# Will this change to a Trainium2 kernel pass its check?

The kernel runs 3 model parts in a row (eva02, sana, gemma270) on the 8 cores of one Trainium2 chip. It is written with Tile and Bass and kept as a source tree under src/, which a build step joins into one file. The check builds it, runs it in the instruction-level simulator with the race detector on, and compares the outputs with a reference. The source before the change passes.

## The change

~~~diff
--- a/src/eva02/attention.py
+++ b/src/eva02/attention.py
@@ -2,11 +2,16 @@
 from src.eva02.mixing import Mixing
 from src.eva02.project import K, Q, V, Projections
 from src.eva02.scores import Maxima
+from src.eva02.tables import table
 from src.gemma270 import cache
 def run(env, s, t):
     pr, mx, mix = Projections(env, s, t), Maxima(env, s, t), Mixing(env, s, t)
     warm = lambda bank, n: spin(env.nc, s, env.arena, bank, env.consts.ident, t["raw"][:, K, 0:512], n, [])
     pr.finish((K, 0))
+    table(env, s, t, 0)
+    trig = table(env, s, t, 1)
+    s.dve.wait(s.dve, trig)
+    s.pool.wait(s.dve, trig)
     pr.finish((Q, 0))
     pr.turn((K, 0))
     pr.finish((K, 1))
@@ -20,6 +25,7 @@
     mx.unit(0, 0, 0, [pr.read[K, 1]])
     pr.finish((V, 0), range(5, 8))
     mx.unit(1, 0, 1, [pr.read[V, 0], pr.read[Q, 0]])
+    s.pe.wait(s.dve, trig)
     pr.matmuls((Q, 1), range(4))
     mx.unit(2, 0, 0)
     pr.finish((Q, 1), range(4, 8))
@@ -62,6 +68,6 @@
     for i in range(2):
         s.hold_all([mix.s_read[i][0], (s.pe, s.pe.n)], env.arena.pairs[i])
     mix.divide(1, 3, end, on_act=True)
-    names = ("a0", "a1", "a2", "a3", "b0", "b1", "b2", "b3", "w_gain", "bias", "raw", "trig", "turn_a", "turn_b", "qk", "val", "probs", "m_row", "max_part", "max_neg", "max_t", "recip", "mix")
+    names = ("expand", "a0", "a1", "a2", "a3", "b0", "b1", "b2", "b3", "w_gain", "bias", "raw", "trig", "turn_a", "turn_b", "qk", "val", "probs", "m_row", "max_part", "max_neg", "max_t", "recip", "mix")
     s.uses(*(t[n] for n in names), env.consts.half, env.consts.first)
 
--- a/src/eva02/own_norm.py
+++ b/src/eva02/own_norm.py
@@ -66,12 +66,10 @@
     turn(3)
     warm(5)
     gains(env, s, t)
-    done = biases(env, s, t)
-    table(env, s, t, 0)
-    table(env, s, t, 1)
+    biases(env, s, t)
     nc.scalar.preload_act_table_set("natural_log_exp_and_others")
-    spin(nc, s, ar, 6, c.ident, t["expand"][:, 0, 0:512], 2, [(s.dve, done)])
-    s.uses(t["m_row"], t["x4"], t["xh"], t["x_own"], t["w_gain"], t["bias"], env.rows.tile, t["angles"], t["expand"], t["trig"], ar.pairs[3], ar.pairs[2])
+    s.uses(t["m_row"], t["x4"], t["xh"], t["x_own"], t["w_gain"], t["bias"], env.rows.tile, t["angles"], ar.pairs[3])
+    s.hold(s.pool, env.expanded, t["expand"])
 def biases(env, s, t):
     nc, ar, v, w = env.nc, env.arena, env.vec_n, env.stream.peek(0)
     s.dve.wait(s.dve, v.ready)
@@ -100,11 +98,4 @@
     for i in range(2):
         for h in range(2):
             env.expanded = s.pool.sig(nc.gpsimd.tensor_copy(ex[:, i, :, h], t["angles"][:, i].unsqueeze(3).to_broadcast([128, 8, 32, 2])))
-def table(env, s, t, i):
-    nc, ar, c = env.nc, env.arena, env.consts
-    s.pe.wait(s.pool, env.expanded)
-    for k in range(8):
-        v = nc.tensor.transpose(ar.bank16(4 + i)[:, k * 128:k * 128 + 128], t["expand"][:, i, k * 128:k * 128 + 128], c.ident)
-    s.dve.wait(s.pe, s.pe.sig(v))
-    s.dve.sig(nc.vector.tensor_copy(t["trig"][:, i], ar.bank16(4 + i)))
 
--- /dev/null
+++ b/src/eva02/tables.py
@@ -0,0 +1,7 @@
+def table(env, s, t, i):
+    nc, ar, c = env.nc, env.arena, env.consts
+    for k in range(8):
+        v = nc.tensor.transpose(ar.bank16(4 + i)[:, k * 128:k * 128 + 128], t["expand"][:, i, k * 128:k * 128 + 128], c.ident)
+    s.dve.wait(s.pe, s.pe.sig(v))
+    return s.dve.sig(nc.vector.tensor_copy(t["trig"][:, i], ar.bank16(4 + i)))
+
~~~

## Review

The diff drops the PE wait on env.expanded from table and moves both table calls into attention.run after pr.finish((K, 0)). Starting from the names in the diff, this asks where expanded, the expand and trig tiles, table and bank16 are set, read or waited for in src/.

~~~text
$ grep -rnE 'expanded|"expand"|"trig"|\btable\(|bank16\(|import table' src
src/common/turn.py:14:            v = nc.tensor.transpose(self.arena.bank16(bank)[0:p, j * 128:j * 128 + 128], src, self.ident)
src/common/turn.py:19:            ps = self.arena.bank16(bank)[0:src.shape[-1], j * 128:j * 128 + 128]
src/common/arena.py:25:    def bank16(self, i):
src/common/vectors.py:27:        ps = self.arena.bank16(bank)[:, 0:self.n]
src/common/env.py:20:        self.expanded = self.h2 = self.normed = None
src/gemma270/hand.py:8:        v = nc.tensor.transpose(ar.bank16(bank)[:, k * 128:k * 128 + 128], t["y1"][:, k * 128:k * 128 + 128], env.consts.ident)
src/gemma270/hand.py:10:    src = ar.bank16(bank)[:, 0:640].rearrange("p (k t) -> p k t", k=5)[:, :, 112:128].rearrange("p k (s b) -> p s k b", b=2)
src/gemma270/mlp.py:62:        x = nc.tensor.transpose(ar.bank16(5)[0:16, k * 128:k * 128 + 128], t["out_T"][:, k, :], env.consts.ident)
src/gemma270/mlp.py:64:    s.dve.sig(nc.vector.tensor_copy(t["out_g"][0:16, :], ar.bank16(5)[0:16, 0:640]))
src/gemma270/cache.py:22:                v = nc.tensor.transpose(ar.bank16(bank)[:, (k - a) * 128:(k - a) * 128 + 128], w[:, k - t0, j * 128:j * 128 + 128], env.consts.ident)
src/gemma270/cache.py:25:            dst, src = t["KT"][:, b, j, a * 128:z * 128], ar.bank16(bank)[:, 0:(z - a) * 128]
src/gemma270/attend.py:21:    p = s.pe.sig(nc.tensor.transpose(ar.bank16(5)[0:8, 0:128], t["m_part"][:], c.ident))
src/gemma270/attend.py:23:    n = s.dve.sig(nc.vector.tensor_reduce(out=t["m_one"][0:8, :], in_=ar.bank16(5)[0:8, 0:128], axis=X, op=MAX))
src/eva02/project.py:39:        a = s.pool.sig(nc.gpsimd.tensor_tensor(out=t["turn_a"][:, b], in0=raw, in1=t["trig"][:, 0, c5], op=MULT))
src/eva02/project.py:41:        m = s.dve.sig(nc.vector.tensor_tensor(out=t["turn_b"][:, b], in0=bank, in1=t["trig"][:, 1, c5], op=MULT))
src/eva02/project.py:55:            v = nc.tensor.transpose(self.ar.bank16(bank)[:, j * 128:j * 128 + 128], t["raw"][:, V, col:col + 128], self.c.ident)
src/eva02/project.py:59:        self.read["val", ch] = (s.act, s.act.sig(nc.scalar.copy(out, self.ar.bank16(bank)[:, 0:512])))
src/eva02/plan.py:3:    "trig": ([128, 2, 1024], BF16, "work", 0),
src/eva02/plan.py:4:    "expand": ([128, 2, 1024], BF16, "work", 4096),
src/eva02/attention.py:65:    names = ("a0", "a1", "a2", "a3", "b0", "b1", "b2", "b3", "w_gain", "bias", "raw", "trig", "turn_a", "turn_b", "qk", "val", "probs", "m_row", "max_part", "max_neg", "max_t", "recip", "mix")
src/eva02/own_norm.py:46:            v = nc.tensor.transpose(ar.bank16(i)[:, k * 128:k * 128 + 128], xh[:, k * 128:k * 128 + 128], c.ident)
src/eva02/own_norm.py:49:        a = s.act.sig(nc.scalar.copy(t[f"a{i}"][:].rearrange("p k c -> p (k c)"), ar.bank16(i)))
src/eva02/own_norm.py:70:    table(env, s, t, 0)
src/eva02/own_norm.py:71:    table(env, s, t, 1)
src/eva02/own_norm.py:73:    spin(nc, s, ar, 6, c.ident, t["expand"][:, 0, 0:512], 2, [(s.dve, done)])
src/eva02/own_norm.py:74:    s.uses(t["m_row"], t["x4"], t["xh"], t["x_own"], t["w_gain"], t["bias"], env.rows.tile, t["angles"], t["expand"], t["trig"], ar.pairs[3], ar.pairs[2])
src/eva02/own_norm.py:99:    ex = t["expand"][:].rearrange("p i (t h j two) -> p i t h j two", t=8, h=2, j=32)
src/eva02/own_norm.py:102:            env.expanded = s.pool.sig(nc.gpsimd.tensor_copy(ex[:, i, :, h], t["angles"][:, i].unsqueeze(3).to_broadcast([128, 8, 32, 2])))
src/eva02/own_norm.py:103:def table(env, s, t, i):
src/eva02/own_norm.py:105:    s.pe.wait(s.pool, env.expanded)
src/eva02/own_norm.py:107:        v = nc.tensor.transpose(ar.bank16(4 + i)[:, k * 128:k * 128 + 128], t["expand"][:, i, k * 128:k * 128 + 128], c.ident)
src/eva02/own_norm.py:109:    s.dve.sig(nc.vector.tensor_copy(t["trig"][:, i], ar.bank16(4 + i)))
~~~

The grep showed the expand tile placed in plan.py at "work" offset 4096 beside trig, and trig read in project.py lines 39 and 41. From the plan.py hits, this asks which other tiles of the plan lie over expand's bytes 4096 to 8191 of work.

~~~text
$ cat -n src/eva02/plan.py | sed -n '1,60p'
1	from src.common.ops import BF16, F32
2	PLAN = {
3	    "trig": ([128, 2, 1024], BF16, "work", 0),
4	    "expand": ([128, 2, 1024], BF16, "work", 4096),
5	    "angles": ([128, 2, 8, 32], BF16, "work", 8192),
6	    "raw": ([128, 3, 1024], BF16, "work", 9216),
7	    "x4": ([128, 4, 1024], BF16, "work", 15360),
8	    "xh": ([128, 2, 1024], BF16, "work", 9216),
9	    "w_gain": ([128, 3, 8, 128], BF16, "work", 23552),
10	    "turn_a": ([128, 2, 512], F32, "work", 15360),
11	    "turn_b": ([128, 2, 512], F32, "work", 19456),
12	    "probs": ([128, 6, 2, 512], BF16, "work", 23552),
13	    "recip": ([128, 512], F32, "work", 35840),
14	    "x_own": ([128, 1024], BF16, "work", 39936),
15	    "xh_m": ([128, 1024], BF16, "work", 37888),
16	    "bias": ([128, 3], F32, "work", 44032),
17	    "bias16": ([128, 8], BF16, "work", 44064),
18	    "x2": ([128, 1024], F32, "work", 0),
19	    "h2T": ([128, 8, 128], BF16, "land", 17472),
20	    "silu": ([128, 3, 448], BF16, "work", 6144),
21	    "hid": ([128, 2, 1344], BF16, "work", 8832),
22	    "hidT": ([128, 2, 11, 128], BF16, "work", 14208),
23	    "y": ([128, 1152], BF16, "work", 19840),
24	    "part_out": ([128, 1024], BF16, "work", 37888),
25	    "stat": ([128, 2, 18], F32, "consts", 5952),
26	    "stat_all": ([128, 2, 2, 18], F32, "consts", 6112),
27	    "own": ([128, 8, 128], BF16, "land", 0),
28	    "h2T_par": ([128, 8, 128], BF16, "land", 2048),
29	    "part_in": ([128, 1024], BF16, "land", 4096),
30	    "stat_par": ([128, 2, 18], F32, "land", 6144),
31	    "val": ([128, 8, 128], BF16, "cache", 18432),
32	    "qk": ([128, 2, 1024], BF16, "cache", 20480),
33	    "m_row": ([128, 1024], BF16, "cache", 24576),
34	    "mix": ([128, 8, 128], BF16, "cache", 26624),
35	    "max_part": ([128, 8, 2, 2], F32, "cache", 28672),
36	    "max_neg": ([128, 2, 8], BF16, "cache", 28800),
37	    "max_t": ([128, 4, 2], F32, "cache", 28864),
38	}
39	PLAN |= {f"{h}{i}": ([128, 8, 128], BF16, "cache", 8192 * n + 2048 * i) for n, h in enumerate("ab") for i in range(4)}
~~~

The grep pointed at project.py lines 39, 41, 55 and 59 for the readers of trig and the uses of bank16. This asks which engine, bank and wait each step of finish and turn uses, and which banks table's banks 4 and 5 could meet.

~~~text
$ cat -n src/eva02/project.py | sed -n '1,62p'
1	from src.common.ops import ADD, FN, MULT
2	from src.eva02.config import half
3	Q, K, V = 0, 1, 2
4	BANK = {(K, 0): 0, (K, 1): 1, (Q, 0): 2, (V, 0): 3, (Q, 1): 4, (V, 1): 5}
5	TURN = {(K, 0): 6, (K, 1): 7, (Q, 0): 6, (Q, 1): 7}
6	class Projections:
7	    def __init__(self, env, s, t):
8	        self.env, self.s, self.t = env, s, t
9	        self.nc, self.ar, self.c = env.nc, env.arena, env.consts
10	        self.raw, self.turned, self.free, self.read = {}, {}, {}, {}
11	        self.w = t["w_gain"]
12	    def matmuls(self, u, ks):
13	        i, ch = u
14	        for k in ks:
15	            for j in range(4):
16	                out = self.ar.bank(BANK[u])[:, j * 128:j * 128 + 128]
17	                v = self.nc.tensor.matmul(out, self.w[:, i, k, :], self.t[f"{'ab'[ch]}{j}"][:, k, :], start=k == 0 and j == 0, stop=k == 7 and j == 3)
18	        return v
19	    def finish(self, u, ks=range(8)):
20	        nc, s, (i, ch) = self.nc, self.s, u
21	        n = s.pe.sig(self.matmuls(u, ks))
22	        s.act.wait(s.pe, n)
23	        out = self.t["raw"][:, i, half(ch)]
24	        self.raw[u] = s.act.sig(nc.scalar.activation(out=out, in_=self.ar.bank(BANK[u]), func=FN.Identity, bias=self.t["bias"][:, i:i + 1], scale=1.0))
25	        self.read[u] = (s.act, self.raw[u])
26	        self.last = n
27	    def turn(self, u, on_pool=False):
28	        nc, s, t, (i, ch) = self.nc, self.s, self.t, u
29	        c5 = half(ch)
30	        bank, raw, b = self.ar.bank(TURN[u]), t["raw"][:, i, c5], len(self.turned) % 2
31	        s.pe.wait(s.act, self.raw[u])
32	        for w in self.free.get(TURN[u], []):
33	            s.pe.wait(*w)
34	        p = s.pe.sig(nc.tensor.matmul(bank, self.c.rot, raw, start=True, stop=True))
35	        s.pool.wait(s.act, self.raw[u])
36	        for w in self.free.get(("turn", b), []):
37	            s.pool.wait(*w)
38	            s.dve.wait(*w)
39	        a = s.pool.sig(nc.gpsimd.tensor_tensor(out=t["turn_a"][:, b], in0=raw, in1=t["trig"][:, 0, c5], op=MULT))
40	        s.dve.wait(s.pe, p)
41	        m = s.dve.sig(nc.vector.tensor_tensor(out=t["turn_b"][:, b], in0=bank, in1=t["trig"][:, 1, c5], op=MULT))
42	        self.free[TURN[u]] = [(s.dve, m)]
43	        lane, eng = (s.pool, nc.gpsimd) if on_pool else (s.dve, nc.vector)
44	        lane.wait(s.pool, a)
45	        lane.wait(s.dve, m)
46	        self.turned[u] = (lane, lane.sig(eng.tensor_tensor(out=t["qk"][:, i, c5], in0=t["turn_a"][:, b], in1=t["turn_b"][:, b], op=ADD)))
47	        self.free["turn", b] = [self.turned[u]]
48	    def values(self, ch, bank, free):
49	        nc, s, t = self.nc, self.s, self.t
50	        s.pe.wait(s.act, self.raw[V, ch])
51	        for w in free:
52	            s.pe.wait(*w)
53	        for j in range(4):
54	            col = ch * 512 + j * 128
55	            v = nc.tensor.transpose(self.ar.bank16(bank)[:, j * 128:j * 128 + 128], t["raw"][:, V, col:col + 128], self.c.ident)
56	        p = s.pe.sig(v)
57	        s.act.wait(s.pe, p)
58	        out = t["val"][:, ch * 4:ch * 4 + 4].rearrange("p a b -> p (a b)")
59	        self.read["val", ch] = (s.act, s.act.sig(nc.scalar.copy(out, self.ar.bank16(bank)[:, 0:512])))
~~~

In plan.py expand (line 4) shares bytes with silu (line 20) and trig (line 3) with x2; in project.py turn reads trig on Pool (line 39) and DVE (line 41), with Q,1 on bank 4 and V,1 on bank 5. From the diff's own_norm.py hunks, this asks who writes expand, which banks precede table and what waits PE keeps on Pool.

~~~text
$ cat -n src/eva02/own_norm.py | sed -n '20,99p'
20	        for i, n in enumerate(("cos", "sin")):
21	            src = g(n)[bass.ds(first, 512), :].rearrange("(t p) c -> p t c", p=128)
22	            nc.gpsimd.dma_start(out=t["angles"][:, i, part * 4:part * 4 + 4], in_=src).then_inc(env.sem("angles"), 16)
23	    x(nc.sync, 3)
24	    pid = nc.sync.partition_id()
25	    nc.sync.dma_start(out=t["x_own"][:], in_=g("x")[bass.ds(pid // 2 * 128, 128), :]).then_inc(env.sem("x_own"), 16)
26	    env.vec_a.load(s, nc.sync, True)
27	    env.rows.load(nc.sync)
28	    env.vec_b.load(s, nc.sync, True)
29	def run(env, s, t, g):
30	    nc, ar, c = env.nc, env.arena, env.consts
31	    loads(env, s, t, g)
32	    c.start(s)
33	    norms, xh_read = {}, {}
34	    def statistics(i):
35	        norms[i] = RowNorm(env, s, ("e_a", "e_a2")[i % 2], EPS)
36	        s.dve.wait_dma(env.sem(f"x{i}"), 16)
37	        for h in range(2):
38	            norms[i].chunk(t["x4"][:, i, half(h)])
39	        norms[i].finish()
40	    def turn(i):
41	        xh = t["xh"][:, i % 2]
42	        if i > 1:
43	            s.dve.wait(s.pe, xh_read[i - 2])
44	        s.pe.wait(*norms[i].apply(xh, t["x4"][:, i]))
45	        for k in range(8):
46	            v = nc.tensor.transpose(ar.bank16(i)[:, k * 128:k * 128 + 128], xh[:, k * 128:k * 128 + 128], c.ident)
47	        xh_read[i] = s.pe.sig(v)
48	        s.act.wait(s.pe, xh_read[i])
49	        a = s.act.sig(nc.scalar.copy(t[f"a{i}"][:].rearrange("p k c -> p (k c)"), ar.bank16(i)))
50	        s.hold(s.act, a, t[f"a{i}"], ar.pairs[i // 2])
51	    s.pool.sig(nc.gpsimd.memset(t["m_row"][:], 0.0))
52	    expand(env, s, t)
53	    statistics(0)
54	    statistics(1)
55	    ready = c.cast(s)
56	    s.pe.wait(s.dve, ready)
57	    warm = lambda n: spin(nc, s, ar, 6, c.ident, c.half[:].rearrange("p a b -> p (a b)"), n, [])
58	    turn(0)
59	    warm(4)
60	    statistics(2)
61	    turn(1)
62	    warm(4)
63	    statistics(3)
64	    env.vec_n.transpose(s, c.ident, ready, 7)
65	    turn(2)
66	    turn(3)
67	    warm(5)
68	    gains(env, s, t)
69	    done = biases(env, s, t)
70	    table(env, s, t, 0)
71	    table(env, s, t, 1)
72	    nc.scalar.preload_act_table_set("natural_log_exp_and_others")
73	    spin(nc, s, ar, 6, c.ident, t["expand"][:, 0, 0:512], 2, [(s.dve, done)])
74	    s.uses(t["m_row"], t["x4"], t["xh"], t["x_own"], t["w_gain"], t["bias"], env.rows.tile, t["angles"], t["expand"], t["trig"], ar.pairs[3], ar.pairs[2])
75	def biases(env, s, t):
76	    nc, ar, v, w = env.nc, env.arena, env.vec_n, env.stream.peek(0)
77	    s.dve.wait(s.dve, v.ready)
78	    b16 = s.dve.sig(nc.vector.tensor_copy(t["bias16"][:], v.cols[:, 8:16]))
79	    s.pe.wait_dma(*env.stream.landed(0))
80	    s.pe.wait(s.dve, b16)
81	    for i in range(3):
82	        x = accumulate(nc, s, ar.bank(6)[:, i:i + 1], [(w[:, i, k, :], t["bias16"][:, k:k + 1]) for k in range(8)])
83	    p = s.pe.sig(x)
84	    s.dve.wait(s.pe, p)
85	    s.uses(t["bias16"])
86	    load, _ = env.stream.take(s)
87	    env.stream.give(s, load, p)
88	    s.hold(s.dve, s.dve.n, env.stream.slot(load))
89	    return s.dve.sig(nc.vector.tensor_tensor(out=t["bias"][:], in0=ar.bank(6)[:, 0:3], in1=v.cols[:, 16:19], op=ADD))
90	def gains(env, s, t):
91	    nc, v, w = env.nc, env.vec_n, env.stream.peek(0)
92	    s.dve.wait_dma(*env.stream.landed(0))
93	    s.dve.wait(s.dve, v.ready)
94	    for k in range(8):
95	        s.dve.sig(nc.vector.tensor_scalar(out=t["w_gain"][:, :, k, :], in0=w[:, :, k, :], scalar1=v.cols[:, k:k + 1], scalar2=None, op0=MULT))
96	def expand(env, s, t):
97	    nc = env.nc
98	    s.pool.wait_dma(env.sem("angles"), 64)
99	    ex = t["expand"][:].rearrange("p i (t h j two) -> p i t h j two", t=8, h=2, j=32)
~~~

The project.py lines showed no Pool wait by PE inside matmuls or finish, so PE's order after expand's Pool writer is open. From the attention.py hunks, this asks what stands between the moved table calls and the uses of banks 4 and 5, and what the final s.uses covers.

~~~text
$ cat -n src/eva02/attention.py | sed -n '1,67p'
1	from src.common.warm import spin
2	from src.eva02.mixing import Mixing
3	from src.eva02.project import K, Q, V, Projections
4	from src.eva02.scores import Maxima
5	from src.gemma270 import cache
6	def run(env, s, t):
7	    pr, mx, mix = Projections(env, s, t), Maxima(env, s, t), Mixing(env, s, t)
8	    warm = lambda bank, n: spin(env.nc, s, env.arena, bank, env.consts.ident, t["raw"][:, K, 0:512], n, [])
9	    pr.finish((K, 0))
10	    pr.finish((Q, 0))
11	    pr.turn((K, 0))
12	    pr.finish((K, 1))
13	    pr.turn((Q, 0))
14	    env.stream.lift("start", s, s.pe, pr.last)
15	    pr.matmuls((V, 0), range(2))
16	    pr.turn((K, 1))
17	    pr.matmuls((V, 0), range(2, 5))
18	    for u in ((K, 0), (Q, 0)):
19	        s.pe.wait(*pr.turned[u])
20	    mx.unit(0, 0, 0, [pr.read[K, 1]])
21	    pr.finish((V, 0), range(5, 8))
22	    mx.unit(1, 0, 1, [pr.read[V, 0], pr.read[Q, 0]])
23	    pr.matmuls((Q, 1), range(4))
24	    mx.unit(2, 0, 0)
25	    pr.finish((Q, 1), range(4, 8))
26	    mx.unit(3, 0, 1)
27	    pr.matmuls((V, 1), range(3))
28	    pr.turn((Q, 1), on_pool=True)
29	    s.pe.wait(*pr.turned[K, 1])
30	    mx.unit(0, 1, 0)
31	    pr.finish((V, 1), range(3, 8))
32	    cache.load_values(env, s, t, s.pe, pr.last)
33	    mx.unit(1, 1, 1)
34	    pr.values(0, 6, pr.free[6])
35	    mx.unit(2, 1, 0)
36	    pr.values(1, 4, [pr.read[V, 1], pr.read[Q, 1]])
37	    s.pe.wait(*pr.free[7][0])
38	    warm(7, 3)
39	    mx.unit(3, 1, 1)
40	    warm(7, 8)
41	    mx.read[3] = [pr.read["val", 0]]
42	    s.pe.wait(*pr.turned[Q, 1])
43	    mx.prepare(0)
44	    rows = mx.rows(0, 6)
45	    mix.open(0, mx.read[0] + mx.read[1])
46	    warm(7, 2)
47	    s.pe.wait(*pr.read["val", 1])
48	    def between(r):
49	        if r == 1:
50	            warm(4, 4)
51	        mx.unit(4 + r // 2, r % 2, 3)
52	    end = mix.chunk(0, 2, rows, between)
53	    mx.prepare(1)
54	    s.pe.wait(*mix.s_read[0][0])
55	    warm(0, 2)
56	    rows = mx.rows(1, 6)
57	    mix.open(1, [])
58	    warm(7, 2)
59	    mix.divide(0, 2, end, on_act=False)
60	    end = mix.chunk(1, 3, rows, between=lambda r: warm(7, 3) if r == 1 else None)
61	    warm(0, 12)
62	    for i in range(2):
63	        s.hold_all([mix.s_read[i][0], (s.pe, s.pe.n)], env.arena.pairs[i])
64	    mix.divide(1, 3, end, on_act=True)
65	    names = ("a0", "a1", "a2", "a3", "b0", "b1", "b2", "b3", "w_gain", "bias", "raw", "trig", "turn_a", "turn_b", "qk", "val", "probs", "m_row", "max_part", "max_neg", "max_t", "recip", "mix")
66	    s.uses(*(t[n] for n in names), env.consts.half, env.consts.first)
~~~

The earlier reads showed the wait and sig calls on the lanes and the s.hold and s.uses calls, but not their meaning. From the s.hold and s.uses lines of the diff, this asks where these methods are defined in src/, and who else calls them.

~~~text
$ grep -rnE 'def (hold|hold_all|uses|wait|sig|spin|open|place|take)\b|\.hold\(|\.hold_all\(|\.uses\(' src
src/sana/layer.py:17:    s.uses(*(t[n] for n in ("xh_s", "hT_s", "every", "qT", "bd", "mix_s", "mixT", "rden", "y")))
src/sana/layer.py:18:    s.uses(env.consts.half, env.vec_b.cols, env.rows.tile)
src/sana/layer.py:43:            s.hold(lane, v, t["part_s"], env.arena.pairs[3], env.arena.pairs[0])
src/sana/layer.py:45:        s.hold(*own[11], env.arena.pairs[1])
src/sana/layer.py:46:        s.hold(*par[11], env.arena.pairs[1], env.arena.pairs[2], t["hidT_s"])
src/sana/layer.py:47:        s.uses(t["h2T_s"], t["h2T_s_par"], env.vec_b.cols, env.consts.half)
src/sana/layer.py:60:        s.hold(*y[2], t["y1"])
src/sana/layer.py:62:        s.uses(t["x3"], t["part_s_in"], t["hidT_s"], env.rows.tile, env.consts.half, *env.arena.pairs[1:4])
src/sana/mlp.py:25:    s.hold(*q[2], ar.pairs[2], ar.pairs[3])
src/sana/mlp.py:27:        s.hold(*got[min(2 * i + 1, 8)], ar.pairs[bank // 2], t["h2T_s"])
src/sana/mlp.py:32:    s.hold(*out[2], t["x3"])
src/sana/enter.py:14:    s.hold(s.dve, b, x)
src/sana/enter.py:24:    s.hold(s.act, c, x)
src/sana/enter.py:54:    s.hold(s.act, k_read - 1, ar.pairs[0])
src/sana/enter.py:55:    s.hold(s.act, k_read, ar.pairs[1])
src/sana/enter.py:56:    s.hold(s.dve, got[0], ar.pairs[1])
src/sana/enter.py:57:    s.hold(s.dve, got[2], ar.pairs[2])
src/sana/enter.py:70:    s.hold(s.dve, s.dve.sig(nc.vector.tensor_copy(t["state"][:], ar.bank(6)[:, 0:297])), t["state"], ar.pairs[3])
src/sana/enter.py:80:    s.hold_all(h[-3:], t["hT_s"])
src/sana/enter.py:82:    s.uses(*(t[n] for n in ("xh_s", "kk", "vv", "bd", "part_in", "x2", "hidT")), env.vec_b.cols, env.consts.half)
src/common/rowbias.py:12:    def wait(self, s):
src/common/rowbias.py:14:    def open(self, ones, out, key, cols, stop=False):
src/common/norm.py:9:        s.uses(*self.m.values(), env.consts.small)
src/common/warm.py:1:def spin(nc, s, arena, bank, lhsT, rhs, n, ready):
src/common/arena.py:14:    def place(self, name, shape, dtype, region, at):
src/common/stream.py:48:            s.hold(s.pe, max(s.pe.n, 1), self.slot(n))
src/common/stream.py:54:    def take(self, s):
src/common/stream.py:62:        s.hold(s.pe, count, self.slot(n))
src/common/lanes.py:5:    def sig(self, inst):
src/common/lanes.py:9:    def wait(self, other, n):
src/common/lanes.py:21:    def hold(self, lane, n, *tensors):
src/common/lanes.py:23:    def hold_all(self, waits, *tensors):
src/common/lanes.py:25:            self.hold(*w, *tensors)
src/common/lanes.py:26:    def uses(self, *tensors):
src/common/lanes.py:31:                self.hold(self.pe, self.pe.n, tensor)
src/common/lanes.py:34:            self.hold(x, x.n, *self.all)
src/common/consts.py:31:        s.uses(self.first)
src/common/consts.py:35:        s.uses(self.full, self.half, self.small)
src/common/vectors.py:15:        s.uses(self.rows)
src/common/vectors.py:30:        s.uses(self.rows, self.cols)
(71 lines in all)
~~~

In own_norm.py PE now lacks two waits: on Pool's env.expanded (line 102) before table, and on DVE's done (line 89, bias and bank 6) from the removed spin. From the grep hit on lanes.py lines 5 to 34, this asks what wait, hold and uses actually emit.

~~~text
$ cat -n src/common/lanes.py | sed -n '1,50p'
1	from contextlib import contextmanager
2	class Lane:
3	    def __init__(self, eng, sem):
4	        self.eng, self.sem, self.n, self.seen = eng, sem, 0, {}
5	    def sig(self, inst):
6	        inst.then_inc(self.sem, 1)
7	        self.n += 1
8	        return self.n
9	    def wait(self, other, n):
10	        if n > self.seen.get(id(other), 0):
11	            self.seen[id(other)] = n
12	            self.eng.wait_ge(other.sem, n)
13	    def wait_dma(self, sem, n):
14	        self.eng.wait_ge(sem, n)
15	class Section:
16	    def __init__(self, nc, sems):
17	        self.pe, self.act, self.dve, self.pool = (
18	            Lane(e, s) for e, s in zip((nc.tensor, nc.scalar, nc.vector, nc.gpsimd), sems)
19	        )
20	        self.done, self.all, self.late, self.norm_read = {}, [], [], {}
21	    def hold(self, lane, n, *tensors):
22	        self.done.setdefault((lane.sem, n), []).extend(t[:] for t in tensors)
23	    def hold_all(self, waits, *tensors):
24	        for w in waits:
25	            self.hold(*w, *tensors)
26	    def uses(self, *tensors):
27	        self.all.extend(tensors)
28	    def close(self):
29	        for tensor, given in self.late:
30	            if not given():
31	                self.hold(self.pe, self.pe.n, tensor)
32	        lanes = [x for x in (self.pe, self.act, self.dve, self.pool) if x.n]
33	        for x in lanes:
34	            self.hold(x, x.n, *self.all)
35	        return self.done
36	class Lanes:
37	    def __init__(self, tc):
38	        self.tc = tc
39	        self.sets = [[tc.alloc_semaphore(f"{e}{i}") for e in ("pe", "act", "dve", "pool")] for i in range(2)]
40	        self.turn = 0
41	    @contextmanager
42	    def section(self, name):
43	        s = Section(self.tc.nc, self.sets[self.turn])
44	        self.turn ^= 1
45	        done = {}
46	        with self.tc.tile_critical(name=name, done=done):
47	            yield s
48	            done.update(s.close())
~~~

The own_norm.py and attention.py lines did not show what runs between own_norm.run and attention.run, where waits on PE or ACT could replace those removed. Following those two modules, this asks who calls them.

~~~text
$ grep -rnE 'own_norm|attention|exchange|release|self\.all|preload_act' src
src/sana/layer.py:7:def attention(env, s, t):
src/sana/layer.py:24:def attention_section(env, t, ex):
src/sana/layer.py:25:    with env.lanes.section("s_attention") as s:
src/sana/layer.py:26:        attention(env, s, t)
src/sana/layer.py:32:        nc.scalar.preload_act_table_set("gelu_apprx_tanh_and_others")
src/sana/layer.py:44:        nc.scalar.preload_act_table_set("abs_reciprocal_sqrt_and_small")
src/schedule.py:1:from src.common import exchange
src/schedule.py:35:    with exchange.opened(env.tc, t, [y0.rows, y1.rows]) as cc:
src/schedule.py:36:        ex = exchange.Exchange(env.tc, cc)
src/schedule.py:39:        sana_layer.attention_section(env, t, ex)
src/schedule.py:44:        gemma_layer.attention_section(env, t, ex)
src/common/lanes.py:20:        self.done, self.all, self.late, self.norm_read = {}, [], [], {}
src/common/lanes.py:27:        self.all.extend(tensors)
src/common/lanes.py:34:            self.hold(x, x.n, *self.all)
src/gemma270/layer.py:2:def attention_section(env, t, ex):
src/gemma270/layer.py:4:    with env.lanes.section("g_attention") as s:
src/gemma270/layer.py:11:        env.nc.scalar.preload_act_table_set("abs_reciprocal_sqrt_and_small")
src/gemma270/mlp.py:11:    nc.scalar.preload_act_table_set("gelu_apprx_tanh_and_others")
src/gemma270/mlp.py:33:    nc.scalar.preload_act_table_set("abs_reciprocal_sqrt_and_small")
src/gemma270/project.py:46:    nc.scalar.preload_act_table_set("exp_and_others")
src/eva02/layer.py:1:from src.eva02 import attention, gate, hidden, mlp_in, own_norm
src/eva02/layer.py:6:        own_norm.run(env, s, t, g)
src/eva02/layer.py:9:    with section("e_attention") as s:
src/eva02/layer.py:10:        attention.run(env, s, t)
src/eva02/gate.py:42:    env.nc.scalar.preload_act_table_set("abs_reciprocal_sqrt_and_small")
src/eva02/own_norm.py:10:    nc.scalar.preload_act_table_set("abs_reciprocal_sqrt_and_small")
src/eva02/own_norm.py:72:    nc.scalar.preload_act_table_set("natural_log_exp_and_others")
src/eva02/mlp_in.py:41:    nc.scalar.preload_act_table_set("silu_and_others")
~~~

In lanes.py hold and uses only fill the done map of tile_critical (lines 21 to 35, 46 to 48), and layer.py lines 6 and 10 put own_norm and attention in different sections, so in attention s.pool is a new Lane that starts at count 0. This asks how layer.py opens both sections and what lies between them.

~~~text
$ cat -n src/eva02/layer.py | sed -n '1,40p'
1	from src.eva02 import attention, gate, hidden, mlp_in, own_norm
2	from src.gemma270 import cache
3	def run(env, t, ex):
4	    section, g = env.lanes.section, lambda n: env.ins["eva02_" + n]
5	    with section("e_norm") as s:
6	        own_norm.run(env, s, t, g)
7	    for i in range(4):
8	        ex.to_partner(f"h{i}", t[f"b{i}"][:], t[f"a{i}"][:])
9	    with section("e_attention") as s:
10	        attention.run(env, s, t)
11	    ex.swap("mix", t["own"][:], t["mix"][:])
12	    env.stream.settle()
13	    with section("e_out") as s:
14	        loads = mlp_in.run(env, s, t)
15	    ex.to_partner("h_mlp", t["h2T_par"][:], t["h2T"][:])
16	    env.stream.settle()
17	    with section("e_gate") as s:
18	        gate.rest(env, s, t, loads)
19	    ex.to_partner("stats", t["stat_par"][:], t["stat"][:])
20	    env.stream.settle()
21	    with section("e_down") as s:
22	        s.hold_all(cache.turn_keys(env, s, t, 0, [2, 3], lanes=(s.act, s.dve)), env.arena.pairs[1])
23	        loads = hidden.down_partner(env, s, t)
24	    ex.to_partner("part", t["part_in"][:], t["part_out"][:])
25	    env.stream.settle()
26	    return loads
~~~

Lanes.section (lanes.py lines 42 to 48) passes done to tile_critical, and whether attention's PE, ACT, DVE and Pool wait on the holds of own_norm depends on it. Following that name, this asks where the docs mention tile_critical and done.

~~~text
$ grep -rnE 'tile_critical|done=|done:' docs
(library or docs, not printed)
~~~

layer.py lines 5 to 10 put four to_partner sends between the sections. The docs grep pointed to 02-tile.md lines 118 to 160 for tile_critical with done. This asks what the hold (pool, expanded) gives attention's PE.

~~~text
$ cat -n docs/trainium-docs/programming-models/02-tile.md | sed -n '116,170p'
(library or docs, not printed)
~~~

02-tile.md showed that, for a section with done=, Tile holds body instructions back for earlier work on their tensors and makes code after the section, where it depends on what the body did with a listed tile, wait until the value listed for that tile is reached, but leaves the order among a body's instructions to the kernel. From attention.py lines 14 and 32, this asks what lift and load_values wait on, what lies at low work offsets, and where pairs are set and held.

~~~text
$ grep -rnE 'wait_ge|def lift|def load_values|self\.pairs|pairs\[2\]|"work", [0-9]{1,4}\)' src
src/sana/layer.py:46:        s.hold(*par[11], env.arena.pairs[1], env.arena.pairs[2], t["hidT_s"])
src/sana/mlp.py:25:    s.hold(*q[2], ar.pairs[2], ar.pairs[3])
src/sana/plan.py:3:    "xh_s": ([128, 1152], BF16, "work", 0),
src/sana/plan.py:4:    "state": ([128, 297], BF16, "work", 2304),
src/sana/plan.py:5:    "rden": ([128, 3, 12], F32, "work", 2912),
src/sana/plan.py:6:    "hT_s": ([128, 9, 128], BF16, "work", 4096),
src/sana/plan.py:7:    "kk": ([128, 1152], BF16, "work", 6400),
src/sana/plan.py:8:    "vv": ([128, 36, 33], BF16, "work", 8704),
src/sana/enter.py:57:    s.hold(s.dve, got[2], ar.pairs[2])
src/common/arena.py:13:        self.pairs = [ctx.enter_context(nc.psum_tensor(f"pair{i}", [128, 1024], F32)) for i in range(4)]
src/common/arena.py:24:        return self.pairs[i // 2][:, i % 2 * 512:i % 2 * 512 + 512]
src/common/stream.py:17:    def lift(self, name, s, lane, count):
src/common/stream.py:34:            self.nc.sync.wait_ge(after[0].sem, after[1])
src/common/stream.py:42:                    self.nc.sync.wait_ge(lane.sem, count)
src/common/lanes.py:12:            self.eng.wait_ge(other.sem, n)
src/common/lanes.py:14:        self.eng.wait_ge(sem, n)
src/common/vectors.py:14:            queue.wait_ge(s.dve.sem, s.dve.sig(self.nc.vector.memset(self.rows[:], 0.0)))
src/gemma270/cache.py:2:def load_values(env, s, t, lane, n):
src/gemma270/cache.py:4:    nc.sync.wait_ge(lane.sem, n)
src/eva02/plan.py:3:    "trig": ([128, 2, 1024], BF16, "work", 0),
src/eva02/plan.py:4:    "expand": ([128, 2, 1024], BF16, "work", 4096),
src/eva02/plan.py:5:    "angles": ([128, 2, 8, 32], BF16, "work", 8192),
src/eva02/plan.py:6:    "raw": ([128, 3, 1024], BF16, "work", 9216),
src/eva02/plan.py:8:    "xh": ([128, 2, 1024], BF16, "work", 9216),
src/eva02/plan.py:18:    "x2": ([128, 1024], F32, "work", 0),
src/eva02/plan.py:20:    "silu": ([128, 3, 448], BF16, "work", 6144),
src/eva02/plan.py:21:    "hid": ([128, 2, 1344], BF16, "work", 8832),
src/eva02/hidden.py:61:    s.hold_all(par.got[-3:], ar.pairs[2])
src/eva02/own_norm.py:74:    s.uses(t["m_row"], t["x4"], t["xh"], t["x_own"], t["w_gain"], t["bias"], env.rows.tile, t["angles"], t["expand"], t["trig"], ar.pairs[3], ar.pairs[2])
~~~

stream.py lines 34 and 42 wait by count on Sync, cache.py line 4 waits on the passed PE count, and no printed low work placement of eva02 is written in attention over expand; the lines did not show who holds pairs 2 in attention. Does the check accept the changed order?

## Verdict

1. The change moves the transposes of expand and the trig copies from section e_norm to e_attention (layer.py 5-10) and drops the e_norm spin with its PE wait on done. 2. Before, PE waited for Pool's env.expanded, and done covered bias and bank 6. 3. For sections with done=, 02-tile.md line 153 has body instructions wait for earlier work on their tensors. The hold (pool, expanded) names the sole e_norm access to expand left, own_norm.py 102. bias and pairs[3] stay in s.uses, so the ACT read of bias (project.py 24) and PE's write of bank 6 wait on e_norm. 4. trig: DVE copies both halves; Pool and DVE wait on the second count before project.py 39 and 41. 5. Banks 4 and 5: PE reaches mx.unit only after turned (K, 0), a DVE count later than trig (attention.py 18-20); before that, apart from table's own transposes into banks 4 and 5, it writes banks 0, 1, 2, 3, 6 and 7. 6. expand bytes 4096 to 8191: silu at 6144 is the eva02 overlap; attention lists expand in uses. lift and load_values take PE counts after the transposes (attention.py 14, 32). 7. Order: in attention.py and project.py PE waits on no DVE count of e_attention before the table copies, so no cycle appears. 8. Weighing most is the missing PE wait, which Tile supplies. Open: the attention hold of pairs[2], likely unchanged, and the full body of lift.

Forecast: passes.

## The check

~~~text
tile_stack_eva02_sana_gemma270.py: 47 modules, 1819 lines
Relative error of output 0 in the simulator: 4.780e-03
Relative error of output 1 in the simulator: 4.270e-03
Relative error of output 2 in the simulator: 5.732e-03
1 passed
~~~

## What the pass rests on

The check passed with three relative errors near 5e-03, so the moved order held. The wait of Pool on trig in attention.py is the candidate to remove; project.py lines 35 to 38 otherwise make Pool wait on ACT's raw count and on what the turn free list holds. This asks which layer runs first and so what occupied trig's work bytes 0 to 4095.

~~~text
$ cat -n src/schedule.py | sed -n '1,60p'
1	from src.common import exchange
2	from src.common.outputs import Gathered
3	from src.eva02 import layer as eva02_layer
4	from src.eva02 import loads as eva02_loads
5	from src.eva02 import plan as eva02_plan
6	from src.gemma270 import layer as gemma_layer
7	from src.gemma270 import loads as gemma_loads
8	from src.gemma270 import plan as gemma_plan
9	from src.sana import layer as sana_layer
10	from src.sana import loads as sana_loads
11	from src.sana import plan as sana_plan
12	def add_loads(env):
13	    e, s, g = (lambda n: env.ins["eva02_" + n]), (lambda n: env.ins["sana_" + n]), (lambda n: env.ins["gemma270_" + n])
14	    eva, sana, st = eva02_loads.loads(e), sana_loads.loads(s), env.stream
15	    st.add(eva[:1])
16	    st.fence("start")
17	    st.add(eva[1:10])
18	    st.add(gemma_loads.keys(g, 0))
19	    st.add(eva[10:])
20	    st.add(gemma_loads.keys(g, 1))
21	    st.add(sana[:5])
22	    st.fence("stats")
23	    st.add(sana[5:9])
24	    st.add(gemma_loads.keys(g, 2))
25	    st.add(sana[9:12])
26	    st.add(gemma_loads.keys(g, 3))
27	    st.add(sana[12:15])
28	    st.fence("states")
29	    st.add(sana[15:])
30	    st.add(gemma_loads.weights(g))
31	def run(env, outs):
32	    add_loads(env)
33	    t = env.arena.place_all(eva02_plan.PLAN | sana_plan.PLAN | gemma_plan.plan())
34	    y0, y1 = (Gathered(env, f"y{i}", t[n], w, outs[i]) for i, (n, w) in enumerate((("y", 1024), ("y1", 1152))))
35	    with exchange.opened(env.tc, t, [y0.rows, y1.rows]) as cc:
36	        ex = exchange.Exchange(env.tc, cc)
37	        sana_layer.enter_section(env, t, ex, eva02_layer.run(env, t, ex))
38	        y0.send(ex)
39	        sana_layer.attention_section(env, t, ex)
40	        y0.store(ex)
41	        sana_layer.mlp_sections(env, t, ex)
42	        y1.send(ex)
43	        y1.store(ex)
44	        gemma_layer.attention_section(env, t, ex)
45	        gemma_layer.mlp_sections(env, t, ex, outs[2])
~~~

The earlier lines showed neither which message a too early read of trig brings nor when. Following the check's uninitialized-read and race-detector messages, this asks where lib/concourse raises them, so that the expected failure can be named.

~~~text
$ grep -rnE 'uninitialized|potentially conflicting|RaceCondition' lib/concourse
(library or docs, not printed)
~~~

This asks how the changed attention.py stands in src/ now, with the exact lines of the table calls and of the DVE and Pool waits on trig.

~~~text
$ cat -n src/eva02/attention.py | sed -n '1,30p'
1	from src.common.warm import spin
2	from src.eva02.mixing import Mixing
3	from src.eva02.project import K, Q, V, Projections
4	from src.eva02.scores import Maxima
5	from src.eva02.tables import table
6	from src.gemma270 import cache
7	def run(env, s, t):
8	    pr, mx, mix = Projections(env, s, t), Maxima(env, s, t), Mixing(env, s, t)
9	    warm = lambda bank, n: spin(env.nc, s, env.arena, bank, env.consts.ident, t["raw"][:, K, 0:512], n, [])
10	    pr.finish((K, 0))
11	    table(env, s, t, 0)
12	    trig = table(env, s, t, 1)
13	    s.dve.wait(s.dve, trig)
14	    s.pool.wait(s.dve, trig)
15	    pr.finish((Q, 0))
16	    pr.turn((K, 0))
17	    pr.finish((K, 1))
18	    pr.turn((Q, 0))
19	    env.stream.lift("start", s, s.pe, pr.last)
20	    pr.matmuls((V, 0), range(2))
21	    pr.turn((K, 1))
22	    pr.matmuls((V, 0), range(2, 5))
23	    for u in ((K, 0), (Q, 0)):
24	        s.pe.wait(*pr.turned[u])
25	    mx.unit(0, 0, 0, [pr.read[K, 1]])
26	    pr.finish((V, 0), range(5, 8))
27	    mx.unit(1, 0, 1, [pr.read[V, 0], pr.read[Q, 0]])
28	    s.pe.wait(s.dve, trig)
29	    pr.matmuls((Q, 1), range(4))
30	    mx.unit(2, 0, 0)
~~~

schedule.py line 37 runs eva02's layer before attention and MLP of sana and gemma, so trig's bytes likely hold no earlier write; the lib hits name exception classes but show no order of the checks. What does the run report once Pool's wait on trig (attention.py line 14) is gone?

s.pool.wait(s.dve, trig) in attention.py line 14 orders Pool's read of trig[:, 0] in turn (project.py line 39) after DVE's copies in table. For turn (K, 0), the waits written in turn otherwise give Pool ACT's raw count alone (line 35), whose PE work precedes the transposes of table, and the free lists are still empty. Writer and reader lie in one section, so Tile adds no wait between them. Without it Pool can multiply by trig before DVE has written it.

~~~diff
--- a/src/eva02/attention.py
+++ b/src/eva02/attention.py
@@ -11,7 +11,6 @@
     table(env, s, t, 0)
     trig = table(env, s, t, 1)
     s.dve.wait(s.dve, trig)
-    s.pool.wait(s.dve, trig)
     pr.finish((Q, 0))
     pr.turn((K, 0))
     pr.finish((K, 1))
~~~

The build should succeed and the run should fail on Pool's tensor_tensor at project.py line 39 in turn (K, 0): likely a bad read reporting uninitialized bytes of trig, otherwise a RaceCondition between that read and DVE's tensor_copy in tables.py.

~~~text
tile_stack_eva02_sana_gemma270.py: 47 modules, 1818 lines
E   concourse.bass_interp.WorkerRaceCondition: Worker process crashed during simulation: 3 (exit code 1), 7 (exit code 1), 8 (exit code 1)
E   Worker 3 raised bass_rust.RaceCondition: Single-core race (core 2)
E   READ(timed_kernel/trig_140) without proper synchronization with prior op WRITE(timed_kernel/trig_140) which is DVE instruction #37, but this READ is only synchronized with DVE instructions through #36.
E   Prior Instruction I-2571 : DVE TensorCopy wait:S[pe1]>=2 out=[dt.bfloat16@timed_kernel/trig_140_set:[[2048, 128], [1, 1024]]] in=[dt.bfloat16@pair2_set:[[2048, 128], [1, 1024]]]  update:S[dve1]++1 layer=timed_kernel
E   Current Instruction I-2620 :  PL TensorTensor wait:S[pe0]>=9 out=[dt.float32@timed_kernel/turn_a_147_set:[[1024, 128], [1, 512]]] in=[dt.bfloat16@timed_kernel/raw_143_set+1024:[[3072, 128], [1, 512]], dt.bfloat16@timed_kernel/trig_140_set:[[2048, 128], [1, 512]]] op=AluOpType.mult  update:S[pool1]++1 layer=timed_kernel
E   Prior WRITE AP: PhysicalAccessPattern(ap=[[2048, 128], [1, 1024]], offset=0, dtype=dt.bfloat16, dynamic_ap_info=None, memref='timed_kernel/trig_140', memsetref='timed_kernel/trig_140_set', shape_register=None, bass_ap=None)
E   Current READ AP: PhysicalAccessPattern(ap=[[2048, 128], [1, 512]], offset=0, dtype=dt.bfloat16, dynamic_ap_info=None, memref='timed_kernel/trig_140', memsetref='timed_kernel/trig_140_set', shape_register=None, bass_ap=None)
E   Shadow view of prior WRITE:291
E   Shadow view of current READ:322
E   Prior Instruction Traceback:
E     File "test_sim_stack_eva02_sana_gemma270.py", line 1161, in test_tile_stack_eva02_sana_gemma270
E       _rtest()
E     File "test_sim_stack_eva02_sana_gemma270.py", line 867, in test_tile_stack_eva02_sana_gemma270
E       _ret = tile_stack_eva02_sana_gemma270_kernel(tc, ins, outs)
E     File "src/main.py:17, in tile_stack_eva02_sana_gemma270_kernel
E       schedule__run(common_env__Env(tc, common_arena__Arena(tc.nc, ctx), ins), outs)
E     File "src/schedule.py:37, in schedule__run
E       sana_layer__enter_section(env, t, ex, eva02_layer__run(env, t, ex))
E     File "src/eva02/layer.py:10, in eva02_layer__run
E       eva02_attention__run(env, s, t)
E     File "src/eva02/attention.py:11, in eva02_attention__run
E       eva02_tables__table(env, s, t, 0)
E     File "src/eva02/tables.py:6, in eva02_tables__table
E       return s.dve.sig(nc.vector.tensor_copy(t["trig"][:, i], ar.bank16(4 + i)))
E   Current Instruction Traceback:
E     File "test_sim_stack_eva02_sana_gemma270.py", line 1161, in test_tile_stack_eva02_sana_gemma270
E       _rtest()
E     File "test_sim_stack_eva02_sana_gemma270.py", line 867, in test_tile_stack_eva02_sana_gemma270
E       _ret = tile_stack_eva02_sana_gemma270_kernel(tc, ins, outs)
E     File "src/main.py:17, in tile_stack_eva02_sana_gemma270_kernel
E       schedule__run(common_env__Env(tc, common_arena__Arena(tc.nc, ctx), ins), outs)
E     File "src/schedule.py:37, in schedule__run
E       sana_layer__enter_section(env, t, ex, eva02_layer__run(env, t, ex))
E     File "src/eva02/layer.py:10, in eva02_layer__run
E       eva02_attention__run(env, s, t)
E     File "src/eva02/attention.py:15, in eva02_attention__run
E       pr.turn((eva02_project__K, 0))
E     File "src/eva02/project.py:39, in turn
E       a = s.pool.sig(nc.gpsimd.tensor_tensor(out=t["turn_a"][:, b], in0=raw, in1=t["trig"][:, 0, c5], op=common_ops__MULT))
E   caused by RuntimeError: in instruction I-2620: OpDebugInfo(OpDebugInfoData { op_name: None, tensorizer_id: None, filename: Some("tile_stack_eva02_sana_gemma270.py"), lineno: Some(494), bass_funcname: Some("eva02_project__Projections.turn"), kernel_name: Some("test_tile_stack_eva02_sana_gemma270:timed_kernel"), 
E   (The other workers' errors are in this exception's `raised`, and on stderr.)
1 failed
~~~

## Why

The change puts DVE's copies into trig (tables.py line 6) in section e_attention, where Pool also reads trig (project.py line 39). For a section with done=, 02-tile.md leaves the order among the instructions of one body to the kernel; here s.pool.wait(s.dve, trig) in attention.py orders that read after both copies. With this wait the check passed; without it, worker 3 raised a RaceCondition between Pool's read in turn (K, 0) and DVE's copy from table 0. The runs do not isolate the hold on expand, the order on banks 4 and 5, or the dropped PE wait on done. In these versions Pool's read of trig held with the copies in the earlier section, or in the same section with Pool's wait, and raced there without it.

Read before the verdict: src/eva02/plan.py:1-60, src/eva02/project.py:1-62, src/eva02/own_norm.py:20-99, src/eva02/attention.py:1-67, src/common/lanes.py:1-50, src/eva02/layer.py:1-40, docs/trainium-docs/programming-models/02-tile.md:116-170.
